# Will this change to a Trainium2 kernel pass its check?

The kernel runs 3 model parts in a row (tinyllama, hgrn, minicpm2) on the 8 cores of one Trainium2 chip. It is written with Tile and Bass and kept as a source tree under src/, which a build step joins into one file. The check builds it, runs it in the instruction-level simulator with the race detector on, and compares the outputs with a reference. The source before the change passes.

## The change

~~~diff
--- a/src/hgrn/plan.py
+++ b/src/hgrn/plan.py
@@ -11,7 +11,7 @@
     ("z", 256, "gatesA", "mix", 6), ("z_fullA", 2048, "upA", "proj2"), ("z_halfA", 2304, "upA", "proj2"),
     ("z_fullB", 2048, "upA", "proj2"), ("z_halfB", 2304, "upA", "proj2"), ("w2T", 576, "gatesB", "qkv3"), ("w2T_all", 4608, "upA", "tail"), ("p2T", 576, "tail", "scores"), ("p2T_all", 4608, "upA", "qkv3"),
     ("z_fullD", 1664, "upA", "mix"), ("z_halfD", 1888, "upA", "mix"),
-    ("xn2", 1024, "gatesA", "up3", 4), ("xg2", 512, "gatesA", "mix", 4), ("xg2_allA", 4096, "upA", "tail"), ("xg2_allB", 4096, "upA", "scores"),
+    ("xn2", 1024, "gatesA", "up3", 4), ("xg2", 512, "gatesA", "mix", 4), ("xg2_allA", 4096, "upA", "tail"), ("xg2_allB", 4096, "upA", "proj3"),
     ("x2T", 1152, "tail", "qkv3"), ("h2T", 576, "tail", "tail"), ("hidT", 192, "tail", "tail"), ("sqT", 576, "tail", "up3", 2), ("lifted", 96, "tail", "tail"), ("roots", 96, "tail", "tail"), ("xg2_allD", 3328, "qkv3", "proj3"),
     ("row4", 512, "gatesB", "proj3", 4), ("hid2", 1024, "gatesB", "up3", 4),
     ("part2", 4096, "tail", "up3", 3), ("y1T", 576, "qkv3", "up3"), ("y1_rows", 3072, "qkv3", "mix"),
--- a/src/minicpm2/plan.py
+++ b/src/minicpm2/plan.py
@@ -17,7 +17,8 @@
 def _past(name):
     def piece(b):
         def fill(ins, t):
-            return [(t[:], ins[name].rearrange("b h (p k) e -> p (b h) (k e)", k=BLOCKS)[:, b : b + STEP])]
+            src = ins[name].rearrange("b h (p k) e -> p (b h) (k e)", k=BLOCKS)
+            return [(t[:, i], src[:, b + i]) for i in range(STEP)]
         return [128, STEP, BLOCKS * 64], fill
     return [piece(b) for b in range(0, SEQS, STEP)]
 def past(cx, name, b, k):
--- a/src/schedule.py
+++ b/src/schedule.py
@@ -14,7 +14,7 @@
 GROUPS = (
     ("mixA", "mixB", "xg1A", "xg1 sums A", "mixC", "xg1B", "xg1 sums B", "xg1C", "xg1 sums C"),
     (
-        "part1A", "y0A", "part1B", "y0 sums A", "part1C", "y0B", "y0 sums B", "zA", "y0C", "y0 sums C", "zB", "xg2A",
+        "part1A", "y0A", "y0 sums A", "part1B", "part1C", "y0B", "y0 sums B", "zA", "y0C", "y0 sums C", "zB", "xg2A",
         "xg2 sums A", "w2T", "xg2B", "zD", "xg2 sums B", "p2T",
     ),
     ("xg2D", "xg2 sums D", "part2A", "p3", "part2B", "part2D", "y2"),
@@ -34,8 +34,8 @@
         cx.stream = Stream(cx, LOADS)
         with tc.manual_schedule(engines=ORDERED):
             start(cx)
-            hgrn(cx, tinyllama(cx))
-            minicpm2(cx)
+            tinyllama(cx)
+            minicpm2(cx, *hgrn(cx))
             cx.exchange.finish()
 def start(cx):
     consts.warm(cx)
@@ -46,7 +46,6 @@
     cx.stream.feed("wgu1", count=4)
     cx.stream.feed("x_own", "own_rows", "bias_o")
     cx.stream.feed("wgu1", count=3)
-    cx.stream.depth = 3
     cx.exchange = Exchange(cx, [[(name, EXCHANGES[name]) for name in group] for group in GROUPS])
 def tinyllama(cx):
     consts.build(cx)
@@ -64,9 +63,7 @@
     some(b, 3)
     up, scale = mlp1.up_by_rows(cx, A, (3, 4, 5)), mlp1.row(cx, A)
     cx.stream.hold(some(up, 1))
-    cx.stream.depth = 4
     cx.stream.feed("wgu1", "wd1")
-    cx.stream.depth = 3
     cx.stream.feed("wg2", "wp2")
     go(b)
     some(up, 6)
@@ -87,17 +84,17 @@
     go(mlp1.down(cx, A, DOWN))
     some(scale, 1)
     up, summed = mlp1.up(cx, C, UP, scale), finish1.reduce(cx, A, 3)
-    for piece in range(3):
-        last = some(up, 1)
+    for piece in range(2):
+        some(up, 1)
         p2.finish_gates(cx, piece)
-    cx.stream.hold(last)
+    cx.stream.hold(some(up, 1))
     some(summed, 1)
-    p2.finish_gates(cx, 3)
-    return summed
-def hgrn(cx, summed):
+    p2.finish_gates(cx, 2)
+    go(summed)
+def hgrn(cx):
     cx.stream.feed("wgu2_rest", "wr2", "wd2")
-    go(mlp1.down(cx, B, DOWN), summed)
-    for piece in (4, 5):
+    go(mlp1.down(cx, B, DOWN))
+    for piece in (3, 4, 5):
         p2.finish_gates(cx, piece)
     go(mlp1.down(cx, C, DOWN))
     gated, summed = gates.run(cx, A, (6, 0, 1, 2, 4)), finish1.reduce(cx, B, 5)
@@ -117,7 +114,7 @@
     scan.along(cx, B)
     scan.send(cx, B, B)
     a, b, last, scale = project2.run(cx, A, A, 3), project2.run(cx, B, B, 4), tail.run(cx, 6, (0, 1)), mlp2.row(cx, A)
-    turning = cache.turn(cx, (3, 7))
+    turning = cache.turn(cx, (2, 5))
     some(a, 2)
     gated = gates.run(cx, C, (5, 6, 0, 1, 2))
     some(gated, 2)
@@ -125,43 +122,46 @@
     scan.along(cx, C)
     for each in stored:
         some(each, 1)
-    some(turning, 4)
     some(last, 1)
     qkv3.prepare(cx)
-    go(*stored)
     some(b, 2)
     scan.send(cx, BODY, C)
+    go(*stored)
     some(scale, 1)
     up = mlp2.up(cx, A, (2, 5), scale)
-    some(up, 3)
-    some(last, 1)
-    cx.stream.feed("v_past", "wr3")
     go(up)
     some(last, 1)
-    go(b, turning)
+    cx.stream.feed("wr3", "v_past")
+    go(b)
     some(last, 1)
-    scale = mlp2.row(cx, B)
-    some(scale, 1)
-    go(mlp2.up(cx, B, (3, 4), scale), last)
-def minicpm2(cx):
+    some(turning, 2)
+    some(last, 1)
+    some(turning, 7)
+    scale = mlp2.row(cx, B, False)
+    go(scale)
+    up = mlp2.up(cx, B, (3, 4))
+    some(up, 2)
+    go(last)
+    return up, turning
+def minicpm2(cx, up, turning):
     asking, scored, mixed, d = qkv3.run(cx), scores.run(cx), mix.run(cx), project2.run(cx, BODY, C, 6)
     some(asking, 1)
+    go(turning)
     some(d, 2)
     go(asking)
     cx.stream.feed("wgu3")
     some(scored, 1)
-    go(d, mlp2.down(cx, A, (4, 5, 7)), scored)
+    go(d, mlp2.down(cx, A, (0, 5, 7)), scored)
     cx.stream.feed("wd3")
     projected, scale = project3.run(cx), mlp2.row(cx, BODY, False)
     go(mixed)
     some(projected, 1)
-    stored = tail.store(cx, (4, 5))
+    stored = tail.store(cx, (0, 5))
     some(stored, 1)
-    some(scale, 1)
-    go(mlp2.up(cx, BODY, (2, 3), scale), mlp2.down(cx, B, (4, 5, 6)), stored, projected)
+    go(up, scale, mlp2.up(cx, BODY, (2, 6)), mlp2.down(cx, B, (3, 4, 5)), stored, projected)
     raised = mlp3.up(cx)
     some(raised, 13)
-    go(mlp2.down(cx, BODY, (4, 5, 6)), raised, mlp3.down(cx))
+    go(mlp2.down(cx, BODY, (2, 3, 6)), raised, mlp3.down(cx))
     for chunk, bank in ((A, 2), (B, 3), (BODY, 1)):
         go(finish2.reduce(cx, chunk, bank))
         finish2.turn(cx, chunk, bank + 3)
~~~

## Review

The change edits src/hgrn/plan.py, src/minicpm2/plan.py and src/schedule.py. This read asks in what order src/schedule.py issues loads, exchanges and stages before the change.

~~~text
$ cat -n src/schedule.py | sed -n '1,80p'
1	from concourse import bass, mybir
2	from src.common import arena, consts, matmul, vectors
3	from src.common.chunks import A, ALL, B, BODY, C
4	from src.common.ctx import BF16, F32, Ctx
5	from src.common.exchange import Exchange
6	from src.common.stream import Stream
7	from src.common.weave import run as go, some
8	from src.tinyllama import plan as p1, inputs, qkv as qkv1, attention, project as project1, mlp as mlp1, finish as finish1
9	from src.hgrn import plan as p2, gates, scan, project as project2, mlp as mlp2, tail, finish as finish2
10	from src.minicpm2 import plan as p3, cache, qkv as qkv3, scores, mix, project as project3, mlp as mlp3, finish as finish3
11	LOADS = vectors.LOADS + p1.LOADS + p2.LOADS + p3.LOADS
12	BUFFERS = consts.BUFFERS + p1.BUFFERS + p2.BUFFERS + p3.BUFFERS + [b for load in LOADS for b in load.buffers()]
13	EXCHANGES = p1.EXCHANGES | p2.EXCHANGES | p3.EXCHANGES
14	GROUPS = (
15	    ("mixA", "mixB", "xg1A", "xg1 sums A", "mixC", "xg1B", "xg1 sums B", "xg1C", "xg1 sums C"),
16	    (
17	        "part1A", "y0A", "part1B", "y0 sums A", "part1C", "y0B", "y0 sums B", "zA", "y0C", "y0 sums C", "zB", "xg2A",
18	        "xg2 sums A", "w2T", "xg2B", "zD", "xg2 sums B", "p2T",
19	    ),
20	    ("xg2D", "xg2 sums D", "part2A", "p3", "part2B", "part2D", "y2"),
21	)
22	UP, DOWN = (6, 0, 1, 2), (3, 4, 5)
23	ORDERED = {getattr(mybir.EngineType, e) for e in ("PE", "Activation", "DVE", "Pool", "SP")}
24	def run(tc, ins, outs):
25	    places = arena.solve(BUFFERS)
26	    with tc.tile_pool(name="arena", bufs=1) as sbuf, tc.psum_pool(name="banks", bufs=1) as psum:
27	        cx = Ctx(tc, dict(ins), outs, sbuf, psum, places)
28	        owned = bass.ds((cx.pid % 6) * 256, 256)
29	        cx.ins["hgrn_w_o_own"] = cx.ins["hgrn_w_o"][:, owned]
30	        cx.ins["hgrn_w_o_rows"] = cx.ins["hgrn_w_o"][bass.ds(cx.pid * 192, 192)]
31	        for name in vectors.OWNED:
32	            cx.ins[name + "_own"] = cx.ins[name][owned]
33	        cx.ins["tinyllama_x_own"] = cx.ins["tinyllama_x"][:, bass.ds(cx.pid * 256, 256)]
34	        cx.stream = Stream(cx, LOADS)
35	        with tc.manual_schedule(engines=ORDERED):
36	            start(cx)
37	            hgrn(cx, tinyllama(cx))
38	            minicpm2(cx)
39	            cx.exchange.finish()
40	def start(cx):
41	    consts.warm(cx)
42	    consts.identity(cx, "ident", BF16)
43	    consts.identity(cx, "ident32", F32)
44	    inputs.load(cx)
45	    cx.stream.feed("vec_rows", "wo1")
46	    cx.stream.feed("wgu1", count=4)
47	    cx.stream.feed("x_own", "own_rows", "bias_o")
48	    cx.stream.feed("wgu1", count=3)
49	    cx.stream.depth = 3
50	    cx.exchange = Exchange(cx, [[(name, EXCHANGES[name]) for name in group] for group in GROUPS])
51	def tinyllama(cx):
52	    consts.build(cx)
53	    qkv1.prepare(cx)
54	    matmul.keep_warm(cx, 7168, 4)
55	    woven = attention.run(cx)
56	    some(woven, 1)
57	    vectors.turn(cx)
58	    gates.prepare(cx)
59	    matmul.keep_warm(cx, 2560, 3)
60	    a, b, c = (project1.run(cx, chunk, n) for n, chunk in enumerate(ALL))
61	    cx.stream.hold(some(a, 1))
62	    cx.stream.feed("wgu1", count=2)
63	    go(a, woven)
64	    some(b, 3)
65	    up, scale = mlp1.up_by_rows(cx, A, (3, 4, 5)), mlp1.row(cx, A)
66	    cx.stream.hold(some(up, 1))
67	    cx.stream.depth = 4
68	    cx.stream.feed("wgu1", "wd1")
69	    cx.stream.depth = 3
70	    cx.stream.feed("wg2", "wp2")
71	    go(b)
72	    some(up, 6)
73	    some(scale, 1)
74	    some(up, 3)
75	    go(scale)
76	    scale = mlp1.row(cx, B)
77	    some(up, 2)
78	    some(scale, 1)
79	    some(up, 2)
80	    go(scale, up)
~~~

The lines showed loads, groups and the start of tinyllama: start, tinyllama, hgrn, minicpm2 and exchange.finish run under manual_schedule. This read asks what order the rest of src/schedule.py gives the matmul stages and their bank arguments.

~~~text
$ cat -n src/schedule.py | sed -n '80,159p'
80	    go(scale, up)
81	    up, scale = mlp1.up(cx, B, UP), mlp1.row(cx, C)
82	    some(up, 1)
83	    some(c, 3)
84	    some(up, 1)
85	    go(c, up)
86	    cx.stream.feed("wgu2")
87	    go(mlp1.down(cx, A, DOWN))
88	    some(scale, 1)
89	    up, summed = mlp1.up(cx, C, UP, scale), finish1.reduce(cx, A, 3)
90	    for piece in range(3):
91	        last = some(up, 1)
92	        p2.finish_gates(cx, piece)
93	    cx.stream.hold(last)
94	    some(summed, 1)
95	    p2.finish_gates(cx, 3)
96	    return summed
97	def hgrn(cx, summed):
98	    cx.stream.feed("wgu2_rest", "wr2", "wd2")
99	    go(mlp1.down(cx, B, DOWN), summed)
100	    for piece in (4, 5):
101	        p2.finish_gates(cx, piece)
102	    go(mlp1.down(cx, C, DOWN))
103	    gated, summed = gates.run(cx, A, (6, 0, 1, 2, 4)), finish1.reduce(cx, B, 5)
104	    some(gated, 2)
105	    some(summed, 1)
106	    some(gated, 1)
107	    go(summed, gated)
108	    scan.along(cx, A)
109	    scan.send(cx, A, A)
110	    go(finish1.store(cx, A, (3, 5)))
111	    stored = [finish1.store(cx, chunk, ring) for chunk, ring in ((B, (0, 1)), (C, (2, 5)))]
112	    go(finish1.reduce(cx, C, 3))
113	    gated = gates.run(cx, B, (6, 0, 1, 2, 4))
114	    cx.stream.hold(some(gated, 1))
115	    cx.stream.feed("wq3", "k_past")
116	    go(gated)
117	    scan.along(cx, B)
118	    scan.send(cx, B, B)
119	    a, b, last, scale = project2.run(cx, A, A, 3), project2.run(cx, B, B, 4), tail.run(cx, 6, (0, 1)), mlp2.row(cx, A)
120	    turning = cache.turn(cx, (3, 7))
121	    some(a, 2)
122	    gated = gates.run(cx, C, (5, 6, 0, 1, 2))
123	    some(gated, 2)
124	    go(a, gated)
125	    scan.along(cx, C)
126	    for each in stored:
127	        some(each, 1)
128	    some(turning, 4)
129	    some(last, 1)
130	    qkv3.prepare(cx)
131	    go(*stored)
132	    some(b, 2)
133	    scan.send(cx, BODY, C)
134	    some(scale, 1)
135	    up = mlp2.up(cx, A, (2, 5), scale)
136	    some(up, 3)
137	    some(last, 1)
138	    cx.stream.feed("v_past", "wr3")
139	    go(up)
140	    some(last, 1)
141	    go(b, turning)
142	    some(last, 1)
143	    scale = mlp2.row(cx, B)
144	    some(scale, 1)
145	    go(mlp2.up(cx, B, (3, 4), scale), last)
146	def minicpm2(cx):
147	    asking, scored, mixed, d = qkv3.run(cx), scores.run(cx), mix.run(cx), project2.run(cx, BODY, C, 6)
148	    some(asking, 1)
149	    some(d, 2)
150	    go(asking)
151	    cx.stream.feed("wgu3")
152	    some(scored, 1)
153	    go(d, mlp2.down(cx, A, (4, 5, 7)), scored)
154	    cx.stream.feed("wd3")
155	    projected, scale = project3.run(cx), mlp2.row(cx, BODY, False)
156	    go(mixed)
157	    some(projected, 1)
158	    stored = tail.store(cx, (4, 5))
159	    some(stored, 1)
~~~

The lines showed the order of every stage down to line 159, including turning on banks 3 and 7 before the change, stored C and mlp2.up A on 2 and 5. Open hazard: after the change turning shares banks 2 and 5 with stored C and mlp2.up A. What do the past loads in src/minicpm2/plan.py declare as tile shape, STEP and lifetimes?

~~~text
$ cat -n src/minicpm2/plan.py | sed -n '1,70p'
1	from src.common import replicated
2	from src.common.ctx import BF16
3	from src.common.stream import Load, by_ktiles
4	from src.minicpm2.config import BLOCKS, KT, PAIRS, SEQS
5	BUFFERS = [
6	    ("kT3", PAIRS * 642 * 2, "tail", "scores"),
7	    ("h3", KT * 24 * 2, "qkv3", "qkv3"), ("flat3", 1280, "qkv3", "qkv3"), ("angles3", 128, "proj2", "qkv3"),
8	    ("rot3", 1024, "qkv3", "qkv3", 3), ("turned3", 512, "qkv3", "qkv3"), ("new_v", 128, "proj2", "mix"),
9	    ("qz", 1880, "proj2", "scores"), ("own3", 48, "proj2", "mix"), ("spread3", 48, "mix", "mix"),
10	    ("weights3", 1284, "scores", "mix"), ("pT3", 720, "mix", "mix"), ("p_new", 144, "proj2", "mix"),
11	    ("m4", 768, "mix", "mix"), ("mA", 48, "mix", "fin3"), ("mB", 48, "mix", "fin3"),
12	    ("p3", 576, "mix", "fin3"), ("p3_all", 4608, "qkv3", "up3"), ("x4", 576, "proj3", "fin3"),
13	    ("h4", KT * 24 * 2, "proj3", "up3"), ("side3", 960, "up3", "up3"), ("hid3", 960, "up3", "up3"), ("hidT3", 192, "up3", "up3"),
14	    ("part3", 768, "up3", "fin3"), ("y2", 768, "fin3", "fin3"), ("recv3", 6144, "qkv3", "fin3"), ("landing", 12288, "qkv3", "fin3"), ("y1_own", 1536, "mix", "fin3"),
15	]
16	STEP = 3
17	def _past(name):
18	    def piece(b):
19	        def fill(ins, t):
20	            return [(t[:], ins[name].rearrange("b h (p k) e -> p (b h) (k e)", k=BLOCKS)[:, b : b + STEP])]
21	        return [128, STEP, BLOCKS * 64], fill
22	    return [piece(b) for b in range(0, SEQS, STEP)]
23	def past(cx, name, b, k):
24	    return cx.stream.arrived[name][b // STEP][:, b % STEP, k * 64 : k * 64 + 64]
25	def _down(ins, t):
26	    w = ins["minicpm2_w_down"].rearrange("(k p) n -> p k n", p=120)
27	    return [(t[:, k, at : at + 512], w[:, k, at : at + 512]) for k in range(4) for at in range(0, 1536, 512)]
28	LOADS = [
29	    Load("k_past", "gatesB", "tail", _past("minicpm2_k_past")),
30	    Load("wq3", "gatesB", "qkv3", by_ktiles(KT, 320, 4, lambda ins: [(at, ins["minicpm2_w_" + x]) for at, x in ((0, "q"), (192, "k"), (256, "v"))])),
31	    Load("v_past", "tail", "mix", _past("minicpm2_v_past")),
32	    Load("wr3", "tail", "proj3", replicated.rows("minicpm2_w_o")),
33	    Load("wgu3", "scores", "up3", by_ktiles(KT, 960, 1, lambda ins: [(0, ins["minicpm2_w_gate"]), (480, ins["minicpm2_w_up"])])),
34	    Load("wd3", "mix", "up3", [([120, 4, 1536], _down)]),
35	]
36	EXCHANGES = {
37	    "p3": [("p3_all", "", [128, 8, 288], BF16)],
38	    "y2": [("recv3", "", [128, 8, 384], BF16), ("landing", "", [128, 8, 768], BF16)],
39	}
~~~

The change lengthens xg2_allB, 4096 bytes from upA, to proj3; whether the arena still fits is open. How does src/common/arena.py place buffers by their stages?

~~~text
$ cat -n src/common/arena.py | sed -n '1,80p'
1	import random
2	from src.common.timeline import STAGE
3	LIMIT = 207 * 1024
4	ALIGN = 32
5	TRIES = 4000
6	def solve(buffers):
7	    rows = []
8	    for name, size, first, last, *slots in buffers:
9	        step, slots = -(-size // ALIGN) * ALIGN, slots[0] if slots else 1
10	        rows.append((step * slots, name, STAGE[first], STAGE[last], step, slots))
11	    assert len({r[1] for r in rows}) == len(rows), "two buffers share a name"
12	    tops = []
13	    for seed in range(TRIES):
14	        shuffle = random.Random(seed)
15	        weight = {r[1]: r[0] * (r[3] - r[2] + 2) * shuffle.uniform(0.4, 1.0) for r in rows}
16	        places, top = _place(sorted(rows, key=lambda r: (-weight[r[1]], r[1])))
17	        if top <= LIMIT:
18	            return places
19	        tops.append(top)
20	    raise AssertionError(f"no room: {min(tops)}; needed by stage {_needed(rows)}")
21	def _place(rows):
22	    placed, places = [], {}
23	    for total, name, first, last, step, slots in rows:
24	        at = 0
25	        for low, high in sorted((o, o + t) for o, t, f, l in placed if f <= last and first <= l):
26	            if at + total <= low:
27	                break
28	            at = max(at, high)
29	        placed.append((at, total, first, last))
30	        places[name] = (at, step, slots)
31	    return places, max(o + t for o, t, _, _ in placed)
32	def _needed(rows):
33	    return {stage: sum(r[0] for r in rows if r[2] <= n <= r[3]) for stage, n in STAGE.items()}
~~~

The lines of src/schedule.py showed turning constructed by cache.turn with a bank pair; its yields and the use of that pair in each step were not shown. How many steps does cache.turn take, and which banks and load pieces does each step use?

~~~text
$ cat -n src/minicpm2/cache.py | sed -n '1,60p'
1	from src.common import transpose
2	from src.common.ctx import BF16
3	from src.minicpm2.config import BLOCKS, PAIRS
4	from src.minicpm2.plan import past
5	def turn(cx, ring):
6	    nc = cx.nc
7	    kT = cx.tile("kT3", [128, PAIRS, 642], BF16)
8	    for j in range(PAIRS):
9	        ps = cx.bank([128, BLOCKS * 128], BF16, ring)
10	        for two in range(2):
11	            blocks = [(k * 128, past(cx, "k_past", 2 * j + two, k)) for k in range(BLOCKS)]
12	            transpose.to_bank(cx, ps, blocks, at=two * 64)
13	        (nc.scalar.copy if j % 2 else nc.vector.tensor_copy)(kT[:, j, 0:640], ps[:])
14	        yield
~~~

The lines of src/schedule.py showed GROUPS, and the change moves y0 sums A before part1B in the second group. How does src/common/exchange.py use the order inside a group?

~~~text
$ cat -n src/common/exchange.py | sed -n '1,80p'
1	from concourse import mybir
2	from concourse.replica_groups import get_cc_xor_peer_info
3	from src.common.ctx import F32
4	GROUPS = [list(range(8))]
5	ARMS = 256
6	FROM_ALL = "recv3"
7	SLOTS = 64
8	LOOSE = 6
9	ROWS = "R p f -> S p R f"
10	class Exchange:
11	    def __init__(self, cx, groups):
12	        self.cx, self.groups, self.at, self.todo, self.unread = cx, groups, -1, [], {}
13	        self._open_next()
14	    def _open_next(self):
15	        self.at += 1
16	        if self.at == len(self.groups):
17	            return
18	        cx, group = self.cx, self.groups[self.at]
19	        self.todo = [name for name, _ in group]
20	        self._settle()
21	        landing = [self._landing(*tile) for _, tiles in group for tile in tiles]
22	        slots = SLOTS if self.at == 0 else 2 * len(group)
23	        self.opening = cx.tc.collective(replica_groups=GROUPS, shared_outs=landing, sems=slots, stream=f"group{self.at % 2}")
24	        self.cc = self.opening.__enter__()
25	        self.free = list(self.cc.sems)
26	    def _landing(self, buffer, chunk, shape, dtype):
27	        tile = self.cx.tile(buffer, shape, dtype, chunk)
28	        if buffer == FROM_ALL:
29	            self.cx.nc.gpsimd.memset(tile[:], 0.0)
30	        return tile[:]
31	    def _sent(self, name):
32	        assert self.todo.pop(0) == name, name
33	        if not self.todo:
34	            self.opening.__exit__(None, None, None)
35	            self._open_next()
36	    def _settle(self, loose=LOOSE):
37	        self.free_sources(*list(self.unread)[: max(len(self.unread) - loose, 0)])
38	    def free_sources(self, *names):
39	        for name in names:
40	            if name in self.unread:
41	                cc, slot, count, sources = self.unread.pop(name)
42	                cc.wait_inc(slot, count, acquire_for_writing=sources, block_collective=True)
43	    def finish(self):
44	        self._settle(0)
45	    def hold(self, instruction):
46	        cx = self.cx
47	        gate = cx.nc.gpsimd.memset(cx.tile("tiny", [1, 1], F32)[:], 0.0)
48	        how = mybir.DependencyInfo(mybir.DependencyClass.Sync, mybir.DependencyReason.DATA)
49	        cx.tc.add_manual_dep(gate.ins, instruction.ins.name, how, reason="one exchange after the other")
50	    def send(self, name, parts, form="repeat"):
51	        assert self.todo[0] == name, (self.todo, name)
52	        self._settle()
53	        cc, arrived, read = self.cc, self.free.pop(), self.free.pop()
54	        total = 0
55	        for dst, src, pattern in parts:
56	            total += cc.remote_dma_broadcast_einops(dst, src, remote_sem=arrived, local_sem=read, **{form: pattern})
57	        cc.wait_inc(arrived, total, acquire=[dst for dst, _, _ in parts])
58	        count = len(parts) * self.cx.nc.gpsimd.remote_dma_broadcast_local_sem_inc
59	        self.unread[name] = (cc, read, count, [src for _, src, _ in parts])
60	        self._sent(name)
61	    def send_192(self, name, full, half, sent_full, sent_half):
62	        self.send(name, [(full, sent_full, ROWS), (half[0:64, 1:9], sent_half, ROWS), (half[64:128, 0:8], sent_half, ROWS)])
63	    def send_words(self, name, dst, src):
64	        self.send(name, [(dst[:].bitcast(F32), src[:].bitcast(F32), ROWS)])
65	    def send_to_rank0(self, name, parts):
66	        assert self.todo[0] == name, (self.todo, name)
67	        cx, cc, arrived = self.cx, self.cc, [self.free.pop() for _ in parts]
68	        for arm in cx.tc.SwitchCoreId([mybir.EngineType.Pool], n=ARMS):
69	            rank = arm.logical % 8
70	            peer = _route(arm, rank, 0)
71	            for (_, slot, src, senders), slots in zip(parts, arrived):
72	                if rank < senders:
73	                    cc.remote_dma(slot(rank), src, remote_sem=slots, pid=peer.peer_pid, routing_id=peer.peer_routing_id, dma_engine_mask=peer.peer_dma_mask)
74	            if rank == 0:
75	                for (dst, _, _, senders), slots in zip(parts, arrived):
76	                    engines = sum(bin(_route(arm, r, 0).peer_dma_mask).count("1") for r in range(senders))
77	                    cc.wait_inc(slots, engines, acquire=[dst])
78	        self._sent(name)
79	def _route(arm, sender, receiver):
80	    return get_cc_xor_peer_info(arm.logical - arm.logical % 8 + sender, sender ^ receiver, node_id_4=arm.node_id_4)
~~~

k_past is listed from gatesB to tail, the arena places by listed stages, and Exchange asserts the order of sends at lines 32 and 51. The change now leaves the last turning steps of k_past until after qkv3 starts. The arena compares STAGE numbers, which src/common/arena.py imports from src/common/timeline.py without printing them. In what order do the stage names stand, so that tail, qkv3, scores and proj3 can be compared?

~~~text
$ cat -n src/common/timeline.py | sed -n '1,40p'
1	NAMES = (
2	    "in", "attn",
3	    "proj",
4	    "upA", "upB", "downA", "upC",
5	    "downB",
6	    "gatesA",
7	    "gatesB",
8	    "proj2",
9	    "tail",
10	    "qkv3", "scores", "mix", "proj3",
11	    "up3", "fin3",
12	)
13	STAGE = {name: n for n, name in enumerate(NAMES)}
14	FIRST, LAST = NAMES[0], NAMES[-1]
~~~

The stage list puts tail just before qkv3, and k_past ends at tail. Lines 5 to 14 of src/minicpm2/cache.py showed one step per pair, with PAIRS from src/minicpm2/config.py still unknown. How many pairs, sequences and blocks are there, so that the 2, 7 and remaining steps can be counted?

~~~text
$ cat -n src/minicpm2/config.py | sed -n '1,40p'
1	from src.tinyllama.config import EIGHT
2	D, SEQS, PAST, HEAD, GROUP = 1536, 24, 640, 64, 3
3	HIDDEN = 480
4	KT, OWNERS, PAIRS, BLOCKS = 12, 6, 12, 5
5	DEPTH = 0.194
6	ROWS = SEQS * GROUP
7	SHARDS = {
8	    "minicpm2_w_q": (None, EIGHT),
9	    "minicpm2_w_k": (None, EIGHT),
10	    "minicpm2_w_v": (None, EIGHT),
11	    "minicpm2_k_past": (None, EIGHT, None, None),
12	    "minicpm2_v_past": (None, EIGHT, None, None),
13	    "minicpm2_w_o": (EIGHT, None),
14	    "minicpm2_w_gate": (None, EIGHT),
15	    "minicpm2_w_up": (None, EIGHT),
16	    "minicpm2_w_down": (EIGHT, None),
17	}
~~~

The change to src/schedule.py puts the first step of qkv3.run ahead of the last turning steps. Which buffers, banks and weights does qkv3.run take before its first yield, and which does qkv3.prepare take?

~~~text
$ cat -n src/minicpm2/qkv.py | sed -n '1,80p'
1	from src.common import norm, replicated, transpose, vectors
2	from src.common.ctx import ALU, BF16, F32
3	from src.minicpm2.config import D, GROUP, KT, ROWS, SEQS
4	def prepare(cx):
5	    nc = cx.nc
6	    a = cx.tile("angles3", [SEQS, 2, 32], BF16)
7	    for i, name in enumerate(("minicpm2_cos", "minicpm2_sin")):
8	        nc.scalar.dma_start(out=a[:, i, :], in_=cx.ins[name][0].partition_broadcast(SEQS))
9	    nc.gpsimd.memset(cx.tile("qz", [128, 940], BF16)[:], 0.0)
10	    for name, n in (("new_v", 64), ("p_new", ROWS)):
11	        nc.gpsimd.memset(cx.tile(name, [128, n], BF16)[:], 0.0)
12	    own = cx.tile("own3", [ROWS, SEQS], BF16)
13	    nc.gpsimd.memset(own[:], 1.0)
14	    for base, step in ((0, 1), (GROUP - 1, -1)):
15	        nc.gpsimd.affine_select(out=own[:], in_=own[:], compare_op=ALU.is_ge, fill=0.0, base=base, pattern=[[-GROUP * step, SEQS]], channel_multiplier=step)
16	def run(cx):
17	    nc = cx.nc
18	    h, sq = replicated.gained(cx, cx["y1T"][:], vectors.columns(cx, "minicpm2_g_a", KT), "h3")
19	    ps = cx.bank([SEQS, 320], F32, (0,))
20	    for k in range(KT):
21	        last = nc.tensor.matmul(ps[:], lhsT=h[:, k, :], rhs=cx.stream.ktile("wq3", k), start=k == 0, stop=k == KT - 1)
22	    scale = norm.scale_columns(cx, replicated.sums_column(cx, sq, 7)[:], D)
23	    flat = cx.tile("flat3", [SEQS, 5, 2, 32], F32)
24	    nc.vector.tensor_scalar(out=flat[:], in0=ps[:].rearrange("t (h s e) -> t h s e", s=2, e=32), scalar1=scale[:], scalar2=None, op0=ALU.mult)
25	    nc.gpsimd.tensor_copy(cx["new_v"][:SEQS], flat[:, 4].rearrange("t s e -> t (s e)"))
26	    turned = _rotate(cx, flat)
27	    yield last
28	    _place(cx, turned)
29	def _rotate(cx, flat):
30	    nc, a = cx.nc, cx["angles3"]
31	    cos, sin = (a[:, i, :].unsqueeze(1).to_broadcast([SEQS, 8, 32]) for i in range(2))
32	    out = cx.tile("turned3", [SEQS, 4, 2, 32], BF16)
33	    heads = flat[:, 0:4].rearrange("t h s e -> t (h s) e")
34	    straight, crossed = cx.tile("rot3", [SEQS, 4, 2, 32], F32), cx.tile("rot3", [SEQS, 4, 2, 32], F32)
35	    nc.vector.tensor_tensor(out=straight[:].rearrange("t h s e -> t (h s) e"), in0=heads, in1=cos, op=ALU.mult)
36	    nc.vector.tensor_tensor(out=crossed[:].rearrange("t h s e -> t (h s) e"), in0=heads, in1=sin, op=ALU.mult)
37	    nc.vector.tensor_tensor(out=out[:, :, 0], in0=straight[:, :, 0], in1=crossed[:, :, 1], op=ALU.subtract)
38	    nc.vector.tensor_tensor(out=out[:, :, 1], in0=straight[:, :, 1], in1=crossed[:, :, 0], op=ALU.add)
39	    return out
40	def _place(cx, turned):
41	    nc, kT, qz = cx.nc, cx["kT3"], cx["qz"]
42	    ps = cx.bank([64, 4, SEQS], BF16, (1,))
43	    for n in range(4):
44	        transpose.to_bank(cx, ps[:, n, :], [(0, turned[:, n].rearrange("t s e -> t (s e)"))])
45	    for two in range(2):
46	        rows = slice(two * 64, two * 64 + 64)
47	        to = qz[rows, two * 3 : two * 3 + 936].rearrange("p (j r) -> p j r", r=78)[:, :, 0:3]
48	        src = ps[:, 0:3, two::2].rearrange("p g j -> p j g")
49	        nc.vector.tensor_scalar(out=to, in0=src, scalar1=0.125, scalar2=None, op0=ALU.mult)
50	        nc.vector.tensor_copy(kT[rows, :, 640], ps[:, 3, two::2])
~~~

The change to src/schedule.py passes False to mlp2.row for chunk B and no scale to mlp2.up, which the signature must accept. What do mlp2.row, mlp2.up and mlp2.down compute, and when is the row scale read?

~~~text
$ cat -n src/hgrn/mlp.py | sed -n '1,80p'
1	from src.common import glu, matmul, norm, pipeline
2	from src.common.ctx import BF16, F32
3	from src.hgrn.config import D, KT, OWNERS
4	def row(cx, whole, on_pool=True):
5	    return norm.gathered_row(cx, cx["sums_allxg2" + whole.name][:OWNERS], D, "row4", (7,), whole.name, on_pool)
6	def up(cx, part, ring, scale=()):
7	    x, n = cx["xg2_all" + part.name], part.n
8	    hid = cx.tile("hid2", [128, 4, n], BF16, part.name)
9	    ktiles = [(k, x[:, k // 2, (k % 2) * n : (k % 2) * n + n]) for k in range(KT)]
10	    for i in (0, 2):
11	        ps = cx.bank([128, 2, 2, n], F32, ring)
12	        for j in range(2):
13	            for side in range(2):
14	                at = side * 512 + (i + j) * 128
15	                last = matmul.accumulate(cx, [(ps[:, j, side], lambda k, at=at: cx.stream.ktile("wgu2", k, "wgu2_rest")[:, at : at + 128])], ktiles)
16	            if j == 0:
17	                yield last
18	        for _ in scale:
19	            pass
20	        glu.gated(cx, ps[:], cx["row4" + part.name][:], hid[:, i : i + 2, :])
21	        yield last
22	def down(cx, part, ring):
23	    hid, n = cx["hid2" + part.name], part.n
24	    out = cx.tile("part2", [128, 8, 2, n], BF16, part.name)
25	    cx.nc.gpsimd.memset(out[:, OWNERS:], 0.0)
26	    def weights(s, m, k):
27	        at = s * 256 + m * 128
28	        return cx.stream.ktile("wd2", k)[:, at : at + 128]
29	    used = [hid, *cx.stream.arrived["wd2"]]
30	    pipeline.sums(cx, "down2", [128, 2, n], ring, OWNERS, [(k, hid[:, k, :]) for k in range(4)], weights, used, (out, lambda s: out[:, s]))
31	    yield
32	    _send(cx, part, out)
33	    yield
34	def _send(cx, part, out):
35	    recv = cx["recv2" + part.name]
36	    cx.exchange.send("part2" + part.name, [(recv[:], out[:].rearrange("p s m t -> p s (m t)"), "R p S f -> S p R f")], form="rearrange")
~~~

Bank 0, 2, 3, 4, 5 and 6 change hands in the last part of src/schedule.py, and partly run stages there may keep one. Which lines in src/minicpm2 open a bank or a ring, and where do generators yield?

~~~text
$ grep -rnE 'cx\.bank\(|yield|pipeline\.sums\(|, bank\b.*\):' src/minicpm2
src/minicpm2/mix.py:7:    ps = cx.bank([128, BLOCKS, ROWS], BF16, (0,))
src/minicpm2/mix.py:12:    new = cx.bank([SEQS, ROWS], BF16, (1,))
src/minicpm2/mix.py:17:    yield
src/minicpm2/mix.py:25:    yield
src/minicpm2/mix.py:31:    ps = cx.bank([64, 6, 128], BF16, (0,))
src/minicpm2/mlp.py:6:    out = cx.live["down3"] = cx.bank([128, 384], F32, (0,))
src/minicpm2/mlp.py:9:    gate, lift = (cx.bank([SEQS, HIDDEN], F32, (n,)) for n in (4, 5))
src/minicpm2/mlp.py:13:        yield last
src/minicpm2/mlp.py:17:    yield
src/minicpm2/mlp.py:18:    ps = cx.bank([120, 4, SEQS], BF16, (6,))
src/minicpm2/mlp.py:22:    yield
src/minicpm2/mlp.py:29:    yield
src/minicpm2/project.py:7:    yield
src/minicpm2/project.py:12:    yield
src/minicpm2/finish.py:9:    yield
src/minicpm2/finish.py:10:    ps = cx.bank([128, 384], F32, (1,))
src/minicpm2/finish.py:29:    yield
src/minicpm2/cache.py:9:        ps = cx.bank([128, BLOCKS * 128], BF16, ring)
src/minicpm2/cache.py:14:        yield
src/minicpm2/scores.py:6:    mixed = cx.live["mixed3"] = cx.bank([128, 6, 64], F32, (6,))
src/minicpm2/scores.py:8:    ps = cx.bank([ROWS, 1024], F32, (2,))
src/minicpm2/scores.py:14:    yield
src/minicpm2/qkv.py:19:    ps = cx.bank([SEQS, 320], F32, (0,))
src/minicpm2/qkv.py:27:    yield last
src/minicpm2/qkv.py:42:    ps = cx.bank([64, 4, SEQS], BF16, (1,))
~~~

Scores opens tiles at banks 6 and 2, the one at 2 with 1024 F32 columns, mix takes 0 and 1, and the `cx.bank(` lines of src/minicpm2/mlp.py take 0, 4, 5 and 6. The order of group two is asserted at line 51 of src/common/exchange.py. The change sends y0 sums A before part1B and moves the remaining stored steps behind scan.send, which line 88 to 111 of src/schedule.py link to finish1. Which step sends y0 and its sums?

~~~text
$ cat -n src/tinyllama/finish.py | sed -n '1,60p'
1	from concourse import mybir
2	from src.common import residual, transpose
3	from src.common.ctx import ACT, BF16
4	def reduce(cx, chunk, bank):
5	    nc, n = cx.nc, chunk.n
6	    y = cx.tile("y0", [128, 2, n], BF16, chunk.name)
7	    residual.reduce_received(cx, cx["recv1" + chunk.name], cx["xn1" + chunk.name][:], y[:], (bank,))
8	    residual.gather(cx, chunk, y, "y0")
9	    sq = cx.tile("sq", [128, 2, n], BF16, "y0" + chunk.name)
10	    nc.scalar.activation(out=sq[:], in_=y[:], func=ACT.Square)
11	    yield
12	    residual.send_sums(cx, chunk, "y0")
13	    yield
14	def store(cx, chunk, ring):
15	    nc, every, banks = cx.nc, cx["y0_all" + chunk.name], []
16	    for half in range(2):
17	        ps = cx.bank([128, 8, 128], BF16, ring)
18	        for i in range(8):
19	            transpose.to_bank(cx, ps[:, i, :], [(0, every[:, 4 * half + i // 2, (i % 2) * 128 : (i % 2) * 128 + 128])])
20	        banks.append(ps)
21	    yield
22	    rows = cx.tile("y0_rows", [128, 2, 8, 128], BF16)
23	    for half, copy in enumerate((nc.vector.tensor_copy, nc.scalar.copy)):
24	        copy(rows[:, half], banks[half][:])
25	    yield
26	    for arm in cx.tc.SwitchCoreId([mybir.EngineType.SP], n=128):
27	        if arm.logical % 8 == 0:
28	            nc.sync.dma_start(out=cx.outs[0][chunk.lo : chunk.lo + 128], in_=rows[:].rearrange("p h i c -> p (h i c)"))
29	    yield
~~~

The last lines showed reduce sending y0 first and its sums in step two, so the new group order matches go(summed) before down B. Turning on banks 2 and 5 is now written after the last steps of stored C and up A, which take the same two banks. Still open is whether h3 lies on k_past.6 or k_past.7, as addresses were not printed. What does the check return?

## Verdict

1. The change moves y0 sums A before part1B, splits past loads into three DMAs, moves turning to banks 2 and 5 and defers half of up B.
2. Exchange line 51 asserts order; finish.py lines 8 and 12 send y0, then sums, and go(summed) precedes down B. The order of sends is closed.
3. Banks: turning starts after go(*stored) and go(up) on 2 and 5; up B pauses after bank 3 is gated, before scores opens its tiles at 2 and 6; down A uses 0, 5, 7; down BODY uses 2, 3, 6 beside 0, 4, 5 of mlp3.up. Closed on those lines; scan.send and residual banks were not read.
4. xg2_allB is read in proj3 and now listed to proj3; whether the arena still fits is open, likely yes.
5. The weightiest risk: k_past ends at tail in the arena, yet three pairs (k_past.6 and .7) are turned after qkv3.run's first step, which writes h3. Addresses were not seen, so whether h3 lies there stays open.

Forecast: passes.

## The check

~~~text
tile_stack_tinyllama_hgrn_minicpm2.py: 44 modules, 1650 lines
Relative error of output 0 in the simulator: 5.338e-03
Relative error of output 1 in the simulator: 7.074e-03
Relative error of output 2 in the simulator: 7.241e-03
1 passed
~~~

## What the pass rests on

The check passed with relative errors of at most 7.241e-03, though the addresses stay unseen. Up B is left suspended after two steps while scores opens 1024 F32 columns (4096 bytes) at bank 2, hence banks 2 and 3. Does the kernel still build if up B is suspended after one step, with bank 3 not yet read?

The some(up, 2) after mlp2.up for B guards bank 3. Its second step issues the rest of the first tile's matmuls and glu.gated, the reading of that bank. With one step, the tile stays half filled while scores.run opens 4096 bytes at bank 2, which reach into bank 3. The PE matmuls of scores then wait for the last use of up B's tile, which needs PE matmuls that stand behind them in the manual order. Tile's scheduler should find the cycle and refuse the build as a deadlock.

~~~diff
--- a/src/schedule.py
+++ b/src/schedule.py
@@ -140,7 +140,7 @@
     scale = mlp2.row(cx, B, False)
     go(scale)
     up = mlp2.up(cx, B, (3, 4))
-    some(up, 2)
+    some(up, 1)
     go(last)
     return up, turning
 def minicpm2(cx, up, turning):
~~~

A deadlock at the build is likely: Tile's scheduler should report that the scores tile at bank 2 waits for the release of up B's tile in bank 3, whose remaining matmuls stand behind it on PE, and the 8 cores should never run.

~~~text
tile_stack_tinyllama_hgrn_minicpm2.py: 44 modules, 1650 lines
E   concourse.bass_interp.DeadlockException: Deadlock detected!
E   Tile wgu3.30_3782 (needed by I-5813, InstRemoteWaitInc from src/common/stream.py:39) is waiting for a slot of tag 'offset=200096 bytes=1920 bufs=1 align_bytes=32' of pool 'arena' (bufs=1); live tiles on the bytes of that tag's free slots: w2T0_2960.
E   Tile bank2_3838 (needed by I-3839, InstMatmult from src/minicpm2/scores.py:11) is waiting for a slot of tag 'offset=4096 bytes=4096 bufs=1 align_bytes=32' of pool 'banks' (bufs=1); live tiles on the bytes of that tag's free slots: bank3_3589.
E   If tiles on the same bytes must be live at the same time, give one of them other bytes, for example with offset= or a larger ring window.
Core 0 deadlocked waiting for tile slot wgu3.30_3782 (space=SB, bytes=245760, tag=Some("offset=200096 bytes=1920 bufs=1 align_bytes=32_arena_95")) in I-5813
Core 0 deadlocked waiting for tile slot bank2_3838 (space=PSUM, bytes=524288, tag=Some("offset=4096 bytes=4096 bufs=1 align_bytes=32_banks_98")) in I-3839
(cores stuck: [0]; every core's waits and its program are in check.log)
1 failed
~~~

## Why

The changed kernel passed with half of up B deferred. In src/schedule.py, some(up, 2) issues the matmuls and glu.gated for the tile in bank 3 before scores.run in src/minicpm2/scores.py opens its 4096-byte tile at bank 2, which reaches into bank 3. With some(up, 1), the rest of that work was written after the first step of scores.run, and Tile's scheduler reported a deadlock at the build: bank2_3838, needed by a scores matmul, waited while bank3_3589 was live. The message also named wgu3.30_3782, waiting while w2T0_2960 was live. The runs do not isolate the regrouped sends, the stream depth, the split loads or the late turning of k_past. In these runs the build held where up B's bank-3 tile was gated before scores opened bank 2, and failed where that gating came later.

Read before the verdict: src/schedule.py:1-80, src/schedule.py:80-159, src/minicpm2/plan.py:1-70, src/common/arena.py:1-80, src/minicpm2/cache.py:1-60, src/common/exchange.py:1-80, src/common/timeline.py:1-40, src/minicpm2/config.py:1-40, src/minicpm2/qkv.py:1-80, src/hgrn/mlp.py:1-80, src/tinyllama/finish.py:1-60.
